# Will this change to a Trainium2 kernel pass its check?

The kernel runs 3 model parts in a row (dinov, qwen, clip) on the 8 cores of one Trainium2 chip. It is written with Tile and Bass and kept as a source tree under src/, which a build step joins into one file. The check builds it, runs it in the instruction-level simulator with the race detector on, and compares the outputs with a reference. The source before the change passes.

## The change

~~~diff
--- a/src/common/norm.py
+++ b/src/common/norm.py
@@ -42,15 +42,10 @@
     return float(magic), float(scale), [float(c / scale) for c in reversed(rest)]
 RSQRT_MAGIC, RSQRT_SCALE, RSQRT_COEFFICIENTS = _polynomial()
 def rsqrt(nc, v, scratch):
-    y, r, p = (scratch(name) for name in "yrp")
-    a0, a1, a2, a3 = RSQRT_COEFFICIENTS
-    nc.vector.tensor_scalar(y.bitcast(I32), v.bitcast(I32), -0.5, RSQRT_MAGIC, op0=ALU.mult, op1=ALU.add)
-    nc.vector.tensor_tensor(r, y, y, op=ALU.mult)
-    nc.vector.tensor_tensor(r, r, v, op=ALU.mult)
-    nc.vector.scalar_tensor_tensor(p, r, a3, r, op0=ALU.add, op1=ALU.mult)
-    for a in (a2, a1):
-        nc.vector.scalar_tensor_tensor(p, p, a, r, op0=ALU.add, op1=ALU.mult)
-    nc.vector.scalar_tensor_tensor(y, p, a0, y, op0=ALU.add, op1=ALU.mult)
+    y = scratch("y")
+    h = scratch("r")
+    nc.gpsimd.memset(h, -0.5)
+    nc.gpsimd.tensor_tensor(y, v, h, op=ALU.pow)
     return y
 def mean_plus_eps(nc, out, total, count, eps):
     return nc.vector.tensor_scalar(out, total, 1.0 / count, eps, op0=ALU.mult, op1=ALU.add)
~~~

## Review

The diff replaces the vector-engine polynomial in rsqrt of src/common/norm.py with a gpsimd memset and a gpsimd pow, and keeps scratch names y and r. Which files of src/ call rsqrt or use its constants, and what scratch does each caller hand in?

~~~text
$ grep -rnE 'rsqrt|RSQRT|mean_plus_eps|ALU\.pow' src
src/qwen/first.py:4:from src.common.norm import by_feature, rsqrt_by_exp
src/qwen/first.py:28:        rsqrt_by_exp(nc, self.r[:], total[:], log[:], k.eps[0:PAIR], 1.0 / D)
src/qwen/project.py:4:from src.common.norm import by_feature, by_token, feature_sums, mean_plus_eps, rsqrt, rsqrt_by_exp, RSQRT_SCALE
src/qwen/project.py:37:        mean_plus_eps(nc, mean, self.ps[:], D, EPS)
src/qwen/project.py:39:        rstd = rsqrt(nc, mean, scratch)
src/qwen/project.py:41:        by_token(nc, self.out, self.xg[:], rstd, RSQRT_SCALE)
src/qwen/project.py:52:        rsqrt_by_exp(k.nc, k.late[:], self.ps[:], log[:], k.eps[:], 1.0 / D)
src/common/norm.py:15:def rsqrt_by_exp(nc, out, total, log, eps, scale=1.0):
src/common/norm.py:43:RSQRT_MAGIC, RSQRT_SCALE, RSQRT_COEFFICIENTS = _polynomial()
src/common/norm.py:44:def rsqrt(nc, v, scratch):
src/common/norm.py:46:    a0, a1, a2, a3 = RSQRT_COEFFICIENTS
src/common/norm.py:47:    nc.vector.tensor_scalar(y.bitcast(I32), v.bitcast(I32), -0.5, RSQRT_MAGIC, op0=ALU.mult, op1=ALU.add)
src/common/norm.py:55:def mean_plus_eps(nc, out, total, count, eps):
src/clip/first.py:4:from src.common.norm import normalize_rows, row_moments, rsqrt
src/clip/first.py:33:    rstd = rsqrt(nc, var[0:n, :], lambda name: k.scratch(f"fn_{name}", f32(P, 1))[0:n, :])
src/clip/norm.py:5:from src.common.norm import by_feature, by_token, centre, feature_sums, mean_plus_eps, rsqrt, RSQRT_SCALE
src/clip/norm.py:30:    mean_plus_eps(nc, var[:], ps[:], DIM, EPS)
src/clip/norm.py:31:    rstd = rsqrt(nc, var[:], lambda name: k.scratch(f"rs_{name}", f32(P, no))[:])
src/clip/norm.py:36:    by_token(nc, cg[:], cg[:], rstd, RSQRT_SCALE)
src/clip/constants.py:7:from src.common.norm import RSQRT_SCALE
src/clip/constants.py:58:    nc.vector.tensor_scalar(cols[:, 0], raw[:, 0], RSQRT_SCALE, None, op0=ALU.mult)
src/dinov/ln1.py:5:from src.common.norm import normalize_rows, row_moments, rsqrt_by_exp
src/dinov/ln1.py:75:        rsqrt_by_exp(self.k.nc, rstd, self.mv[0 : self.n, 1:2], rstd, self.k.eps[0 : self.n])
src/dinov/oproj.py:4:from src.common.norm import by_feature, by_token, centre, feature_sums, rsqrt_by_exp
src/dinov/oproj.py:105:    rsqrt_by_exp(nc, rstd[:], st[:, TG : 2 * TG], rstd[:], k.eps[:], 1.0 / D)
~~~

The grep listed three calls of rsqrt: src/qwen/project.py:39, src/clip/first.py:33 and src/clip/norm.py:31, and uses of RSQRT_SCALE at src/qwen/project.py:41, src/clip/norm.py:36 and src/clip/constants.py:58. Hazard one is a scale applied twice or wrongly. How does _polynomial in src/common/norm.py set that scale, and is the old y smaller than the true root by it?

~~~text
$ cat -n src/common/norm.py | sed -n '1,60p'
1	import numpy as np
2	from src.common.basics import ACTF, ALU, I32, repeat
3	from src.common.compute import accumulate
4	def row_moments(nc, rows, stats, mv, width, pieces=None):
5	    count = rows.shape[1] // width
6	    pieces = range(count) if pieces is None else pieces
7	    for i in pieces:
8	        nc.vector.bn_stats(out=stats[:, i, :], in_=rows[:, i * width : (i + 1) * width])
9	    if count - 1 in pieces:
10	        nc.vector.bn_aggr(out=mv, in_=stats[:, 0:count])
11	def normalize_rows(nc, out, rows, mv, rstd):
12	    return nc.vector.tensor_scalar(
13	        out=out, in0=rows, scalar1=mv[:, 0:1], scalar2=rstd, op0=ALU.subtract, op1=ALU.mult
14	    )
15	def rsqrt_by_exp(nc, out, total, log, eps, scale=1.0):
16	    nc.scalar.activation(log, total, ACTF.Ln, bias=eps, scale=scale)
17	    return nc.scalar.activation(out, log, ACTF.Exp, scale=-0.5)
18	def feature_sums(nc, ones, out, values, tiles=None):
19	    count = values.shape[1]
20	    first, end = tiles or (0, count)
21	    pairs = ((ones, values[:, m, :]) for m in range(first, end))
22	    return accumulate(nc, out, pairs, start=first == 0, stop=end == count)
23	def centre(nc, out, sums, x, width):
24	    return nc.vector.scalar_tensor_tensor(
25	        out=out, in0=repeat(sums, 1, x.shape[1]), scalar=-1.0 / width, in1=x, op0=ALU.mult, op1=ALU.add
26	    )
27	def by_feature(engine, out, x, vector, op):
28	    return engine.tensor_tensor(out=out, in0=x, in1=repeat(vector, 2, x.shape[2]), op=op)
29	def by_token(nc, out, x, row, scale=None):
30	    row = repeat(row, 1, x.shape[1])
31	    if scale is None:
32	        return nc.vector.tensor_tensor(out=out, in0=x, in1=row, op=ALU.mult)
33	    return nc.vector.scalar_tensor_tensor(out=out, in0=row, scalar=scale, in1=x, op0=ALU.mult, op1=ALU.mult)
34	def _polynomial():
35	    magic = 0x5F37642F
36	    v = np.exp2(np.linspace(0, 2, 20001)[:-1]).astype(np.float32)
37	    y0 = (magic - v.view(np.int32) // 2).astype(np.int32).view(np.float32).astype(np.float64)
38	    r = v.astype(np.float64) * y0 * y0
39	    mid, half = (r.max() + r.min()) / 2, (r.max() - r.min()) / 2
40	    nodes = mid + half * np.cos(np.pi * (np.arange(5) + 0.5) / 5)
41	    scale, *rest = np.polyfit(nodes, nodes**-0.5, 4)
42	    return float(magic), float(scale), [float(c / scale) for c in reversed(rest)]
43	RSQRT_MAGIC, RSQRT_SCALE, RSQRT_COEFFICIENTS = _polynomial()
44	def rsqrt(nc, v, scratch):
45	    y, r, p = (scratch(name) for name in "yrp")
46	    a0, a1, a2, a3 = RSQRT_COEFFICIENTS
47	    nc.vector.tensor_scalar(y.bitcast(I32), v.bitcast(I32), -0.5, RSQRT_MAGIC, op0=ALU.mult, op1=ALU.add)
48	    nc.vector.tensor_tensor(r, y, y, op=ALU.mult)
49	    nc.vector.tensor_tensor(r, r, v, op=ALU.mult)
50	    nc.vector.scalar_tensor_tensor(p, r, a3, r, op0=ALU.add, op1=ALU.mult)
51	    for a in (a2, a1):
52	        nc.vector.scalar_tensor_tensor(p, p, a, r, op0=ALU.add, op1=ALU.mult)
53	    nc.vector.scalar_tensor_tensor(y, p, a0, y, op0=ALU.add, op1=ALU.mult)
54	    return y
55	def mean_plus_eps(nc, out, total, count, eps):
56	    return nc.vector.tensor_scalar(out, total, 1.0 / count, eps, op0=ALU.mult, op1=ALU.add)
~~~

Line 41 takes RSQRT_SCALE as the leading coefficient of a degree-four fit and line 42 divides the others by it, so the old y is the true root divided by the scale. The pow would give the true root. At src/qwen/project.py, named by the grep: does line 41 still multiply by the scale, and what feeds mean and scratch?

~~~text
$ cat -n src/qwen/project.py | sed -n '1,60p'
1	from src.common.arena import bf16, f32
2	from src.common.basics import ACTF, ALU, AXIS, P, repeat
3	from src.common.compute import accumulate
4	from src.common.norm import by_feature, by_token, feature_sums, mean_plus_eps, rsqrt, rsqrt_by_exp, RSQRT_SCALE
5	from src.qwen.config import D, EPS, HALF, HEADS, KT, OCOLS, OWN, PAIR
6	class Norm:
7	    def __init__(self, k, x, gain, layer, out, tag, urgent=False):
8	        self.k, self.x, self.out, self.tag = k, x, out, tag
9	        self.urgent, self.part = urgent, {}
10	        self.gain = lambda m0, m1: k.vector(gain, layer)[:, m0:m1]
11	    def squares(self, m0=0, m1=KT):
12	        k, nc, xt = self.k, self.k.nc, self.k.xt[self.x]
13	        if m0 == 0:
14	            self.sq = k.work1.tile(bf16(P, KT, OWN), name=f"sq_{self.tag}", tag="sq")
15	            self.xg = k.work1.tile(f32(P, KT, OWN), name=f"xg_{self.tag}", tag="xg")
16	        nc.scalar.activation(self.sq[:, m0:m1, :], xt[:, m0:m1, :], ACTF.Square)
17	        by_feature(nc.vector, self.xg[:, m0:m1, :], xt[:, m0:m1, :], self.gain(m0, m1), ALU.mult)
18	        if self.urgent:
19	            return
20	        self.part[m0] = part = k.small.tile(bf16(P, OWN), name="sq_sum", tag="sq_sum")
21	        with nc.allow_low_precision("rounded once per partition, like the squares"):
22	            nc.vector.tensor_reduce(
23	                part[:], self.sq[:, m0:m1, :].rearrange("p m t -> p t m"), axis=AXIS.X, op=ALU.add
24	            )
25	    def sums(self, m0=0, m1=KT):
26	        k, nc = self.k, self.k.nc
27	        if m0 == 0:
28	            self.ps = k.banks.take(f32(P, OWN), f"ps_n_{self.tag}", late=True)
29	        if self.urgent:
30	            feature_sums(nc, k.ones[:], self.ps[:], self.sq, (m0, m1))
31	        else:
32	            accumulate(nc, self.ps[:], [(k.ones[:], self.part[m0][:])], start=m0 == 0, stop=m1 == KT)
33	    def scale(self):
34	        k, nc = self.k, self.k.nc
35	        scratch = lambda name: k.small.tile(f32(P, OWN), name=f"rs_{name}_{self.tag}", tag=f"rs_{name}", bufs=1)[:]
36	        mean = scratch("v")
37	        mean_plus_eps(nc, mean, self.ps[:], D, EPS)
38	        k.banks.give(self.ps)
39	        rstd = rsqrt(nc, mean, scratch)
40	        k.exchange.settle(k.hs)
41	        by_token(nc, self.out, self.xg[:], rstd, RSQRT_SCALE)
42	class LateNorm(Norm):
43	    def squares(self, m0=0, m1=KT):
44	        k, nc, xt = self.k, self.k.nc, self.k.xt[self.x]
45	        if m0 == 0:
46	            self.sq = k.work1.tile(bf16(P, KT, OWN), name=f"sq_{self.tag}", tag="sq")
47	        by_feature(nc.vector, self.out[:, m0:m1, :], xt[:, m0:m1, :], self.gain(m0, m1), ALU.mult)
48	        nc.scalar.activation(self.sq[:, m0:m1, :], xt[:, m0:m1, :], ACTF.Square)
49	    def scale(self):
50	        k = self.k
51	        log = k.small.tile(f32(P, OWN), name="late_ln", tag="n_r")
52	        rsqrt_by_exp(k.nc, k.late[:], self.ps[:], log[:], k.eps[:], 1.0 / D)
53	        k.banks.give(self.ps)
54	        k.exchange.gather("late", k.late_all[:], k.late[:])
55	class Projections:
56	    def __init__(self, k, layer, x):
57	        self.k, self.layer, self.x = k, layer, x
58	        self.kv = k.kv[:, x]
59	        self.q_src, self.q_rope = [None, None], [None, None]
60	        self.parts = x + 1
~~~

The grep named src/clip/norm.py lines 30, 31 and 36 as a second caller of rsqrt with the same scale, and the fit in src/common/norm.py makes that scale the missing factor of the old result. Where does this caller apply the scale, and does a branch skip it?

~~~text
$ cat -n src/clip/norm.py | sed -n '1,60p'
1	from concourse import bass
2	from src.common.arena import bf16, f32
3	from src.common.basics import ACTF, ALU, P
4	from src.common.compute import add_up
5	from src.common.norm import by_feature, by_token, centre, feature_sums, mean_plus_eps, rsqrt, RSQRT_SCALE
6	from src.common.planner import act, Cost, dve, mm
7	from src.clip.config import DIM, EPS, GROUP, MT
8	from src.clip.constants import TABLE_OF
9	def sums(k, values, no):
10	    ps = k.bank("t", f32(P, no))
11	    feature_sums(k.nc, k.ones[:], ps[:], values)
12	    return ps
13	def layer_norm(k, ch, l, which):
14	    nc, no = k.nc, ch.own
15	    cols = MT * no
16	    x, h = k.t[f"x_{ch.name}"], k.t[f"h{'am'[which]}_{ch.name}"]
17	    gain, bias = k.vector(("g_a", "g_m")[which], l), k.vector(("b_a", "b_m")[which], l)
18	    yield Cost(("act", act(cols)), ("pe", 0.35), join=True, bank="t", rank=1)
19	    xb = k.scratch("ln_x", bf16(P, MT, no))
20	    nc.scalar.copy(xb[:], x[:])
21	    ps = sums(k, xb, no)
22	    yield Cost(("dve", dve(cols * 1.2)), ("act", act(cols)), join=True, rank=1)
23	    c = k.scratch("ln_c", f32(P, MT, no))
24	    centre(nc, c[:], ps[:], x[:], DIM)
25	    sq = k.scratch("ln_sq", bf16(P, MT, no))
26	    nc.scalar.activation(sq[:], c[:], ACTF.Square)
27	    yield Cost(("pe", 0.35), ("dve", 8 * dve(no, 0.14)), join=True, bank="t", rank=1)
28	    ps = sums(k, sq, no)
29	    var = k.scratch("ln_var", f32(P, no))
30	    mean_plus_eps(nc, var[:], ps[:], DIM, EPS)
31	    rstd = rsqrt(nc, var[:], lambda name: k.scratch(f"rs_{name}", f32(P, no))[:])
32	    yield Cost(("pool", 0.1 + cols / 500), rank=1)
33	    cg = k.scratch("ln_cg", f32(P, MT, no))
34	    by_feature(nc.gpsimd, cg[:], c[:], gain, ALU.mult)
35	    yield Cost(("dve", 2 * dve(cols * 1.1)), join=True, rank=1)
36	    by_token(nc, cg[:], cg[:], rstd, RSQRT_SCALE)
37	    k.exchange.settle(kind=("h", ch.name))
38	    own = h[:, bass.ds(k.rank_dve, 1), :, :].rearrange("p o m t -> p (o m) t")
39	    k.mark = by_feature(nc.vector, own, cg[:], bias, ALU.add)
40	def add_bias(k, ch, l, name):
41	    yield Cost(("pool", 0.1 + MT * ch.own / 500), join=True, rank=4, needs=[("cols", TABLE_OF[name])])
42	    x = k.t[f"x_{ch.name}"]
43	    by_feature(k.nc.gpsimd, x[:], x[:], k.vector(name, l), ALU.add)
44	def reduce_partials(k, ch, which, arrival):
45	    nc, cols = k.nc, MT * ch.own
46	    yield Cost(("pe", mm(cols)), bank="t", keep=True, rank=1)
47	    x, part, recv = k.t[f"x_{ch.name}"], k.t[f"part_{ch.name}"], k.t[f"recv{which}_{ch.name}"]
48	    ps = k.bank("t", f32(P, MT, ch.own))
49	    own = part[:, bass.ds(k.rank_pe, 1), :, :].rearrange("p o m t -> p (o m) t")
50	    add_up(nc, k.ident[:], ps[:], [own], stop=False)
51	    yield Cost(("pe", mm(cols, GROUP - 1)), ("dve", dve(cols)), join=True, free=True, needs=[arrival], rank=1)
52	    add_up(nc, k.ident[:], ps[:], (recv[:, j] for j in range(GROUP - 1)), start=False)
53	    nc.vector.tensor_tensor(x[:], x[:], ps[:], op=ALU.add)
~~~

Both callers still apply the scale: src/qwen/project.py:41 and src/clip/norm.py:36 pass RSQRT_SCALE to by_token unconditionally, and bias is added after it at src/clip/norm.py:39. The third use, src/clip/constants.py:58, multiplies a raw column. Does that column serve the scale-less call at src/clip/first.py:33, and is it set apart from the layer gains?

~~~text
$ cat -n src/clip/constants.py | sed -n '30,85p'
30	    odd = {"b_qk4": ("b_q", "b_k"), "b_v4": ("b_v", "b_v")}
31	    def vector(name):
32	        if name in odd:
33	            lower, upper = odd[name]
34	            return Vector(name, 1, LAYERS, (slice(0, HD), last(lower)), (slice(HD, P), last(upper)))
35	        if name.endswith("01"):
36	            return Vector(name, 2, LAYERS, rows_of(k.ins[name[:-2]], slice(0, 256)))
37	        return Vector(name, MT, LAYERS, rows_of(k.ins[name]))
38	    segment = k.segment("loads")
39	    k.vector.add(VectorTable(f"vec{table}", segment, [vector(name) for name in TABLES[table]])).load(engine)
40	def spread_vectors(k, table):
41	    vectors = next(t for t in k.vector.tables if t.name == f"vec{table}")
42	    vectors.turn(k.nc, k.ident, k.bank("t", bf16(P, vectors.rows.shape[0])))
43	    vectors.make_columns(k.segment("keep"))
44	    vectors.keep(k.nc)
45	    if table == 1:
46	        bias = k.vector("b_qk4", n=LAYERS, rows=slice(HD, P))
47	        k.nc.vector.tensor_copy(k.tile("b_k4", f32(HD, LAYERS))[:], bias)
48	def spread_rest(k):
49	    for table, use in ((1, 1), (2, 2), (0, 2)):
50	        yield Cost(("pe", 0.2), ("dve", 0.25), bank="t", rank=6, needs=[("vec", use)], sets=("cols", table))
51	        spread_vectors(k, table)
52	def load_first_gains(k, engine):
53	    raw = k.tile("first_raw", bf16(P, 2, MT), "loads")
54	    for i, name in enumerate(("g_a", "b_a")):
55	        engine.dma_start(out=raw[:, i, :], in_=k.ins[name][0].rearrange("(p m) -> p m", m=MT))
56	def spread_first_gains(k):
57	    nc, raw, cols = k.nc, k.t["first_raw"], k.tile("first_cols", f32(P, 2, MT), "loads")
58	    nc.vector.tensor_scalar(cols[:, 0], raw[:, 0], RSQRT_SCALE, None, op0=ALU.mult)
59	    nc.vector.tensor_copy(cols[:, 1], raw[:, 1])
~~~

The remaining caller is src/clip/first.py:33, which the grep showed without any use of RSQRT_SCALE in that file. The diff hands it a root that is no longer divided by the scale. Which gain multiplies the normalised rows after line 33, and which engines write var and read rstd there?

~~~text
$ cat -n src/clip/first.py | sed -n '1,60p'
1	from src.common.arena import bf16, f32
2	from src.common.basics import ACTF, ALU, P
3	from src.common.compute import turn
4	from src.common.norm import normalize_rows, row_moments, rsqrt
5	from src.common.planner import act, Cost
6	from src.clip.config import CHUNKS, DIM, EPS, GROUP, MT
7	def make_startup_tile(k):
8	    k.tile("startup", bf16(P, len(CHUNKS), DIM), "start")
9	def first_residual(k, ch):
10	    nc, no = k.nc, ch.own
11	    yield Cost(
12	        ("pe", 0.4), ("act", act(MT * no)), bank="t", rank=6, needs=[("rows", ch.name)],
13	        sets=("residual", ch.name),
14	    )
15	    ps = k.bank("t", f32(P, MT, no))
16	    pick = k.t[f"pick{ch.n}"][:]
17	    for m in range(MT):
18	        nc.tensor.matmul(ps[:, m, :], k.t[f"rows_{ch.name}"][:, m * P : (m + 1) * P], pick, start=True, stop=True)
19	    x = k.tile(f"x_{ch.name}", f32(P, MT, no))
20	    nc.scalar.copy(x[:], ps[:])
21	def first_norm(k, ch):
22	    nc, n = k.nc, ch.n
23	    rows = k.t[f"rows_{ch.name}"]
24	    gain, bias = k.t["first_cols"][:, 0], k.t["first_cols"][:, 1]
25	    yield Cost(("dve", 1.8), ("dve", 1.6), ("dve", 0.5), needs=[("rows", ch.name)], rank=4)
26	    h = k.tile(f"h0_{ch.name}", bf16(P, GROUP, MT, ch.own), slot=f"part_{ch.name}")
27	    stats = k.scratch("fn_stats", f32(P, 4, 6))
28	    mv = k.scratch("fn_mv", f32(P, 2))
29	    row_moments(nc, rows, stats[0:n], mv[0:n], 320)
30	    var = k.scratch("fn_var", f32(P, 1))
31	    nc.vector.tensor_scalar(var[0:n, :], mv[0:n, 1:2], EPS, None, op0=ALU.add)
32	    xn = k.t["startup"][:, ch.index, :]
33	    rstd = rsqrt(nc, var[0:n, :], lambda name: k.scratch(f"fn_{name}", f32(P, 1))[0:n, :])
34	    normalize_rows(nc, xn[0:n, :], rows, mv[0:n], rstd)
35	    for m in range(MT):
36	        last = {"sets": ("normed", ch.name)} if m == MT - 1 else {}
37	        on_act = m % 3 == 1 if ch is CHUNKS[0] else m % 3
38	        yield Cost(("pe", 0.1), (("act", 0.4) if on_act else ("dve", 0.25)), join=m == 0, bank="mm", rank=4, **last)
39	        ps = k.bank("mm", bf16(P, n))
40	        turn(nc, k.ident, [(ps[:], xn[0:n, m : m + MT * (P - 1) + 1 : MT])])
41	        dst, src = h[:, :, m, :], ps[:].rearrange("p (r t) -> p r t", r=GROUP)
42	        if on_act:
43	            nc.scalar.activation(dst, src, ACTF.Identity, bias=bias[:, m : m + 1], scale=gain[:, m : m + 1])
44	        else:
45	            k.mark = nc.vector.tensor_scalar(
46	                dst, src, gain[:, m : m + 1], bias[:, m : m + 1], op0=ALU.mult, op1=ALU.add
47	            )
~~~

The diff issues ALU.pow with memset and tensor_tensor on gpsimd, while the first grep showed no ALU.pow in src/ before it. A refusal is the second hazard, since an engine may reject that operation. Where do lib/concourse sources mention pow or limit the operations of gpsimd tensor_tensor?

~~~text
$ grep -rnE '\bpow\b|AluOpType\.pow' lib/concourse
(library or docs, not printed)
~~~

The grep showed pow in lib/concourse/alu_op_type.py and, for Pool, in lib/concourse/numerics/gpsimd.py from line 55. The src/clip/constants.py:58 and src/clip/first.py:24,42-46 lines showed the scale folded into the first gain for the scale-less call. lib/concourse/numerics/gpsimd.py lines 50-115 follow: is float pow with a tensor exponent accepted on Pool, and what does it return?

~~~text
$ cat -n lib/concourse/numerics/gpsimd.py | sed -n '50,115p'
(library or docs, not printed)
~~~

The scale reaches the results of all three callers, at src/qwen/project.py:41, at src/clip/norm.py:36 and, through the first gain, at src/clip/constants.py:58. A third hazard is order on gpsimd: the two new instructions join its stream, and src/qwen/project.py:40 settles an exchange after them. Which lines of src/ issue work or waits on gpsimd, and where are settle and scratch defined?

~~~text
$ grep -rnE 'gpsimd|def settle|def scratch' src
src/qwen/project.py:102:        self.k.nc.gpsimd.tensor_tensor(out, cs[:, 0], cs[:, 1], op=ALU.add)
src/qwen/constants.py:45:    nc.gpsimd.memset(k.ones32[:], 1.0)
src/qwen/constants.py:72:    nc.gpsimd.memset(k.mask[:, :, 0:CHUNK], 0.0)
src/qwen/constants.py:75:        nc.gpsimd.tensor_copy(m, repeat(k.blk[:, v, :], 2, OWN))
src/qwen/constants.py:76:        nc.gpsimd.tensor_tensor(
src/qwen/gate.py:47:            k.nc.gpsimd.tensor_copy(
src/common/constants.py:13:        self.nc.gpsimd.tensor_copy(self.ident[:], ident_f[:])
src/common/constants.py:25:    nc.gpsimd.memset(tile[:], 0.0)
src/common/constants.py:27:        nc.gpsimd.affine_select(
src/common/exchange.py:42:    def settle(self, *tiles, kind=None, left=0):
src/common/exchange.py:71:        local = self._local(kind, [self.nc.gpsimd.remote_dma_broadcast_local_sem_inc] * N_CORES, [src])
src/clip/norm.py:34:    by_feature(nc.gpsimd, cg[:], c[:], gain, ALU.mult)
src/clip/norm.py:43:    by_feature(k.nc.gpsimd, x[:], x[:], k.vector(name, l), ALU.add)
src/clip/config.py:43:    def scratch(self, name, kind):
src/clip/project.py:11:        k.nc.gpsimd.memset(k.t[f"kown_{ch.name}"][HD:P, 2, :], 0.0)
src/clip/project.py:12:        k.nc.gpsimd.memset(k.t[f"mix_{ch.name}"][HD:P, 2, :], 0.0)
src/clip/project.py:31:    k.nc.gpsimd.tensor_copy(hv[:].rearrange("p m (r t) -> p m r t", r=GROUP), src)
src/clip/weights.py:31:    k.nc.gpsimd.memset(k.tile("w_o", bf16(P, 3, DIM), "w_att")[HD:P, 2, :], 0.0)
src/dinov/stages.py:31:    k.nc.gpsimd.memset(k.mix_exact[:], 0.0)
src/dinov/stages.py:32:    k.nc.gpsimd.memset(k.v[:, :, :, E:VW], 1.0)
src/dinov/ln1.py:19:        nc.gpsimd.dma_start(out=k.bias_row[:, i, :], in_=ins[name][:].rearrange("(o n) -> o n", o=1))
src/dinov/ln1.py:38:    k.vectors.load(k.nc.gpsimd)
~~~

The module models pow on Pool in float32, with an exponent array, and its docstring puts the result at most one ulp from the true power, so it is not divided by any scale. The grep placed settle at src/common/exchange.py:42 and, at line 71, the gpsimd attribute remote_dma_broadcast_local_sem_inc handed to _local. Do settle or a broadcast put a wait on gpsimd?

~~~text
$ cat -n src/common/exchange.py | sed -n '20,98p'
20	        self.tc, self.nc = tc, tc.nc
21	        self._block = contextlib.ExitStack()
22	        self.cc = None
23	    def open(self, landing, kinds, reads, alternate=False):
24	        self.close()
25	        landing = [t if isinstance(t, bass.AP) else t[:] for t in landing]
26	        block = self.tc.collective(
27	            replica_groups=EVERYONE, shared_outs=landing, sems=kinds + reads, alternate_barrier_sems=alternate
28	        )
29	        self.cc = self._block.enter_context(block)
30	        self._arrival_sems, self._read_sems = list(self.cc.sems[:kinds]), list(self.cc.sems[kinds:])
31	        self._kinds, self._reading, self._due = {}, [], {}
32	    def close(self):
33	        if self.cc is not None:
34	            self.settle()
35	            self._block.close()
36	            self.cc = None
37	    def _arrival(self, kind):
38	        if kind not in self._kinds:
39	            assert self._arrival_sems, f"{kind} is one kind too many, besides {[*self._kinds]}"
40	            self._kinds[kind] = self._arrival_sems.pop(0)
41	        return self._kinds[kind]
42	    def settle(self, *tiles, kind=None, left=0):
43	        names = {t[:].tensor.name for t in tiles}
44	        chosen = [
45	            r for r in self._reading
46	            if (names and any(s.tensor.name in names for s in r.sources)) or (kind is not None and r.kind == kind)
47	        ]
48	        if not tiles and kind is None:
49	            chosen = self._reading[: len(self._reading) - left]
50	        wait = lambda read, core: self.cc.wait_inc(
51	            read.sem, read.counts[core], acquire_for_writing=read.sources, block_collective=True
52	        )
53	        uneven = [r for r in chosen if len(set(r.counts)) > 1]
54	        for read in chosen:
55	            if read not in uneven:
56	                wait(read, 0)
57	        for arm in self.tc.SwitchCoreId([ENG.Pool], n=ARMS) if uneven else ():
58	            for read in uneven:
59	                if read.counts[Here(arm).core]:
60	                    wait(read, Here(arm).core)
61	        self._read_sems += [r.sem for r in chosen]
62	        self._reading = [r for r in self._reading if r not in chosen]
63	    def _local(self, kind, counts, sources):
64	        if not self._read_sems:
65	            self.settle(left=len(self._reading) - 1)
66	        read = _Read(kind, self._read_sems.pop(0), counts, sources)
67	        self._reading.append(read)
68	        return read.sem
69	    def _broadcast(self, kind, dst, src, **pattern):
70	        sem = self._arrival(kind)
71	        local = self._local(kind, [self.nc.gpsimd.remote_dma_broadcast_local_sem_inc] * N_CORES, [src])
72	        inc = self.cc.remote_dma_broadcast_einops(dst, src, remote_sem=sem, local_sem=local, **pattern)
73	        self.cc.wait_inc(sem, inc, acquire=[dst])
74	    def gather(self, kind, dst, src):
75	        self._broadcast(kind, dst, src, repeat="R p f -> S p R f")
76	    def scatter(self, kind, dst, src):
77	        self._broadcast(kind, dst, src, rearrange="R p S f -> S p R f")
78	    def _issue(self, core_here, transfers, sem, local=None):
79	        transfers = [core_here.transfer(mask, pieces, sem) for mask, pieces in transfers]
80	        if transfers:
81	            self.cc.remote_dma_fused(transfers, local_sem=local)
82	        else:
83	            self.cc.wait_entry_barrier(synchronizes=[])
84	    def send(self, kind, transfers, landing, sources, wait=True):
85	        sem, counts = self._arrival(kind), arrivals(transfers)
86	        reads = [sum(engine_count(mask) for mask, _ in transfers(core)) for core in range(N_CORES)]
87	        local = self._local(kind, reads, sources)
88	        own_wait = wait and len(set(counts)) > 1
89	        for arm in self.tc.SwitchCoreId([ENG.Pool], n=ARMS):
90	            here = Here(arm)
91	            self._issue(here, transfers(here.core), sem, local)
92	            if own_wait and counts[here.core]:
93	                self.cc.wait_inc(sem, counts[here.core], acquire=landing)
94	        if wait and not own_wait:
95	            self.cc.wait_inc(sem, counts[0], acquire=landing)
96	        if not wait:
97	            due = self._due.setdefault(kind, [0] * N_CORES)
98	            due[:] = [a + b for a, b in zip(due, counts)]
~~~

The grep over src/ showed gpsimd work in other files and scratch defined at src/clip/config.py:43, which both CLIP callers use for the new y and r tiles. Another open hazard is a slot reused before its reader on the vector engine is done. How does this scratch place its tiles?

~~~text
$ cat -n src/clip/config.py | sed -n '20,75p'
20	    index: int
21	    n: int
22	    row0: int
23	    @property
24	    def own(self) -> int:
25	        return self.n // GROUP
26	    def seen(self):
27	        return CHUNKS[: self.index + 1]
28	CHUNKS = (Chunk("a", 0, 128, 0), Chunk("b", 1, 128, 256), Chunk("c", 2, 64, 512))
29	class Clip(Layer):
30	    name = "clip"
31	    def __init__(self, program, ins, out):
32	        super().__init__(program, ins, out)
33	        self.psum = self.rotations("all")
34	        self.t = {}
35	        self.events = {}
36	        self.marks = []
37	        self.mark = None
38	        self.now = 0.0
39	        self.log = None
40	    def tile(self, name, kind, segment="keep", slot=None):
41	        self.t[name] = self.segment(segment).tile(kind, name, tag=slot)
42	        return self.t[name]
43	    def scratch(self, name, kind):
44	        return self.segment("temp").tile(
45	            kind, name, bufs=TEMP_BUFS.get(name, 2), room=TEMP_ROOM.get(name, 0)
46	        )
47	    def bank(self, tag, kind):
48	        return self.psum.tile(kind, name=f"ps_{tag}", tag=tag)
49	def tile_groups(n, count=MT):
50	    size = 4 if n == P else 5
51	    return [(at, min(size, count - at)) for at in range(0, count, size)]
52	TEMP_ROOM = {
53	    "pt": 2048, "ln_x": 640, "ln_c": 1280, "ln_sq": 640, "ln_var": 128, "rs_y": 128, "rs_r": 128, "rs_p": 128,
54	    "ln_cg": 1280, "x_out": 640,
55	}
56	TEMP_BUFS = {
57	    "probs": 7, "smask": 4, "tanh": 2, "up_z": 2, "rowmax": 8,
58	    "x_out": 3,
59	}
~~~

The lines read so far show true-root values meeting RSQRT_SCALE in all three callers. A factor that is lost might cancel if the check compared only a direction, as after a later normalisation of the CLIP output or of the query and key. Where does the Norm of src/qwen/project.py get used?

~~~text
$ grep -rnE 'Norm\(|layer_norm\(|first_norm\(|\.scale\(\)' src
src/qwen/stages.py:62:        return steps_of(Attention(k, 1, x), Norm(k, x, "g_m", 1, k.hs[:], f"m1{x}"))
src/qwen/project.py:42:class LateNorm(Norm):
src/qwen/project.py:65:            self.norm = Norm(
src/clip/stages.py:32:    yield from first_norm(k, ch)
src/clip/stages.py:49:        yield from layer_norm(k, ch, l, 1)
src/clip/stages.py:59:            yield from layer_norm(k, ch, l + 1, 0)
src/clip/first.py:21:def first_norm(k, ch):
src/clip/norm.py:13:def layer_norm(k, ch, l, which):
src/dinov/qk.py:52:        chunks[0].scale()
src/dinov/qk.py:66:        chunks[1].scale()
src/dinov/qk.py:78:        chunks[2].scale()
src/dinov/qk.py:104:        chunks[3].scale()
src/dinov/qk.py:111:        chunks[4].scale()
~~~

The last grep showed Norm at src/qwen/stages.py:62 and src/qwen/project.py:65, and layer_norm at src/clip/stages.py:49 and 59; it did not show whether a second norm follows. src/clip/config.py:43-46 shows rotating scratch, two buffers by default, but not its reader tracking. settle shows SwitchCoreId on Pool; the position of its waits in the gpsimd stream was not shown. Which result does the changed kernel give?

## Verdict

1. The change replaces the vector-engine polynomial of src/common/norm.py:44-54 with a memset and a pow on gpsimd.
2. Value: lines 41-42 divide the fit by its leading coefficient, so the old y was the root divided by RSQRT_SCALE. Near r = 1 the fourth Taylor coefficient of r**-0.5 is 35/128, so the scale is likely near 0.27. The pow returns the true root (lib/concourse/numerics/gpsimd.py).
3. The callers still multiply by the scale: src/qwen/project.py:41, src/clip/norm.py:36, and src/clip/constants.py:58 for src/clip/first.py:33, whose gain is applied at lines 42-46. Each normalised result shrinks by that factor. The CLIP biases are added unscaled (src/clip/norm.py:39, src/clip/first.py:43-46), so a later norm is not likely to cancel it.
4. Refusal: that library page allows pow on Pool alone, where the change puts it; likely accepted.
5. Race: y and h remain scratch tiles, rotating in CLIP (src/clip/config.py:43-46) and with one buffer in Qwen (src/qwen/project.py:35). Producer and reader are now on gpsimd and vector; Tile likely adds the waits, but its tracking was not read, so this stays open.
6. Deadlock: settle at src/common/exchange.py:42-60 can switch on Pool; its place in the gpsimd stream was not read, so this stays open, weighed lower.
7. The value error weighs most: wrong values.

Forecast: wrong values.

## The check

~~~text
tile_stack_dinov_qwen_clip.py: 49 modules, 3753 lines
Relative error of output 0 in the simulator: 2.994e-03
Relative error of output 1 in the simulator: 5.319e-01
Relative error of output 2 in the simulator: 7.094e-01
E   AssertionError: relative error 5.318876e-01 > 2e-2 in output 1
E   assert 0.5318875817124726 < 0.02
1 failed
~~~

## Finding the cause

The run gave errors of 5.319e-01 in output 1 and 7.094e-01 in output 2, with output 0 at 2.994e-03, so the kernel built, ran and computed wrong values. The lines read show three uses of RSQRT_SCALE and one place that defines it, src/common/norm.py:43. Does a scale of one, which matches what pow returns, bring both outputs under 2e-2?

The message names output 1 with a relative error of 5.318876e-01 against 2e-2; output 2 stands at 7.094e-01. The old rsqrt returned the root divided by RSQRT_SCALE, because src/common/norm.py:41-42 takes the leading coefficient of the fit out of the polynomial. The callers put it back: src/qwen/project.py:41 and src/clip/norm.py:36 through by_token, and src/clip/constants.py:58 through the first gain used with src/clip/first.py:33. The changed line with op=ALU.pow returns the full root, yet line 43 still sets the scale from the fit. Every one of those three uses then multiplies by a surplus factor, likely near 0.27. Setting the scale to 1.0 keeps the gpsimd pow and removes that factor.

~~~diff
--- a/src/common/norm.py
+++ b/src/common/norm.py
@@ -40,7 +40,7 @@
     nodes = mid + half * np.cos(np.pi * (np.arange(5) + 0.5) / 5)
     scale, *rest = np.polyfit(nodes, nodes**-0.5, 4)
     return float(magic), float(scale), [float(c / scale) for c in reversed(rest)]
-RSQRT_MAGIC, RSQRT_SCALE, RSQRT_COEFFICIENTS = _polynomial()
+RSQRT_SCALE = 1.0
 def rsqrt(nc, v, scratch):
     y = scratch("y")
     h = scratch("r")
~~~

The check likely passes: outputs 1 and 2 fall below 2e-2, since the root from pow is within one ulp and the scale no longer shrinks it. Output 0 likely stays at 2.994e-03, as the src/dinov callers use rsqrt_by_exp. The order of the instructions is unchanged, so no race or deadlock is likely.

~~~text
tile_stack_dinov_qwen_clip.py: 49 modules, 3753 lines
Relative error of output 0 in the simulator: 2.994e-03
Relative error of output 1 in the simulator: 6.162e-03
Relative error of output 2 in the simulator: 6.220e-03
1 passed
~~~

## Why

Before the change, rsqrt in src/common/norm.py returned approximately the root divided by RSQRT_SCALE, since _polynomial divides the other coefficients of its fit by the leading one. The changed rsqrt raises v to the power -0.5 without that divisor, while the fit's scale was still multiplied in at src/qwen/project.py:41, src/clip/norm.py:36 and src/clip/constants.py:58. That run gave errors of 5.319e-01 in output 1 and 7.094e-01 in output 2. Replacing line 43 with RSQRT_SCALE = 1.0, and nothing else, brought them to 6.162e-03 and 6.220e-03, and the check passed. The runs do not isolate the share of each use.

Here the check passed where RSQRT_SCALE matched the factor left out of rsqrt's result, and failed where rsqrt left out no factor while the fit's scale stayed.

Read before the verdict: src/common/norm.py:1-60, src/qwen/project.py:1-60, src/clip/norm.py:1-60, src/clip/constants.py:30-85, src/clip/first.py:1-60, lib/concourse/numerics/gpsimd.py:50-115, src/common/exchange.py:20-98, src/clip/config.py:20-75.
